# Will this change to a Trainium2 kernel pass its check?

The kernel runs 4 model parts in a row (falcon, t5enc, olmo, t5dec) on the 8 cores of one Trainium2 chip. It is written with Tile and Bass and kept as a source tree under src/, which a build step joins into one file. The check builds it, runs it in the instruction-level simulator with the race detector on, and compares the outputs with a reference. The source before the change passes.

## The change

~~~diff
--- a/src/t5dec/config.py
+++ b/src/t5dec/config.py
@@ -25,7 +25,7 @@
 )
 UNITS_B = ("V2 X0", "V3 G0 K4")
 UNITS_C = ("K5", "K6 V4 V5 K7")
-UNITS_X = ("v6 w6", "v7 w7", "", "")
-WARM_MIX2, WARM_U2 = 13, 7
+UNITS_X = ("v6", "w6", "v7", "w7")
+WARM_MIX2 = 10
 DOWN_AHEAD, DOWN_BEHIND = (0, 1, 2), (3, 4, 5, 6, 7)
 
--- a/src/t5dec/cross.py
+++ b/src/t5dec/cross.py
@@ -86,22 +86,21 @@
     ps[1] = cross_scores(st, 1)
     for par in range(2):
         cross_max(st, 1, par, ps[1][par])
+    cross_transpose(st, 0, 0)
+    cross_evacuate(st, 0, 0, 0)
+    cross_transpose(st, 0, 1)
+    cross_evacuate(st, 0, 1, 0)
+    for par in range(2):
         cross_exp(st, 1, par, ps[1][par])
-    cross_transpose(st, 0, 0)
-    cross_evacuate(st, 0, 0)
     units(st, UNITS_X[1])
-    cross_transpose(st, 0, 1)
-    cross_evacuate(st, 0, 1)
+    cross_mix(st, 0, 0)
     units(st, UNITS_X[2])
-    cross_transpose(st, 1, 0)
-    cross_evacuate(st, 1, 0)
-    cross_mix(st, 0, 0)
+    cross_mix(st, 0, 1)
     units(st, UNITS_X[3])
-    cross_mix(st, 0, 1)
-    cross_transpose(st, 1, 1)
-    cross_evacuate(st, 1, 1, 5)
-    cross_mix(st, 1, 0)
     send(0, cross_mixed(st, 0))
-    cross_mix(st, 1, 1)
+    for par in range(2):
+        cross_transpose(st, 1, par)
+        cross_evacuate(st, 1, par)
+        cross_mix(st, 1, par)
     send(1, cross_mixed(st, 1))
 
--- a/src/t5dec/ffn.py
+++ b/src/t5dec/ffn.py
@@ -1,19 +1,19 @@
 from src.common.config import ACTF, ALU, F32, KD, P
-from src.t5dec.config import T
+from src.t5dec.config import T, half
 def ffn_banks(st):
     for n in range(5):
         st.t[f"ffps{n}"] = st.bank("ff", [P, 2, T], n=n)
     st.t["ffup4"] = st.bank("ff_up", [P, T])
 def ffn_part(st, n, which):
     return st.t["ffup4"][:] if (n, which) == (4, 1) else st.t[f"ffps{n}"][:, which, :]
-def ffn_matmuls(st, n, u_all, slots):
+def ffn_matmuls(st, n, u_all, a):
     for which, name in enumerate(("wg", "wu")):
-        for k in slots:
+        for k in range(KD):
             w = st.t[f"{name}{k // 4}"][:].rearrange("p k (q n) -> p k n q", n=5)
-            first = k == 0 and (which == 0 or n == 4)
-            last = k == KD - 1 and (which == 1 or n == 4)
-            u = u_all[:, 8 * (k % 2) + k // 2, :]
-            st.sum(ffn_part(st, n, which), [(w[:, k % 4, n, :], u)], start=first, stop=last)
+            first = (a, k) == (0, 0) and (which == 0 or n == 4)
+            last = (a, k) == (1, KD - 1) and (which == 1 or n == 4)
+            pair = (w[:, k % 4, n, :], u_all[:, a, k, :])
+            st.sum(ffn_part(st, n, which)[:, half(a)], [pair], start=first, stop=last, skip_group_check=True)
 def ffn_hidden(st, n, rsb):
     nc = st.nc
     gs, gl, us = (st.tile(f"{name}{n}", [P, T], F32) for name in ("gs", "gl", "us"))
--- a/src/t5dec/plan.py
+++ b/src/t5dec/plan.py
@@ -17,7 +17,7 @@
 BANKS = dict(
     g_a=5, hT=(4, 5), qsT=2, rsb1=5, ksT=3, ss=(2, 3), vs=1, ss_r=4, ss_p=5, ss_m=4,
     v=0, xs=5, g_c=5, g_m=4, o=(2, 3), o_row=4,
-    qc=(2, 3), rs2=1, cs=((4, 6), (2, 4)), cs_p=((1, 6), (1, 2)), cs_m=(7, 3), cs_x=(0, 6), co=(2, 4), co_row=5,
+    qc=(2, 3), rs2=1, cs=((4, 6), (2, 4)), cs_p=((1, 6), (1, 2)), cs_m=(7, 3), cs_x=(0, 6), co=(2, 3), co_row=5,
     x2n=(0, 1), ff=(2, 4, 5, 6, 7), ff_up=3, rs3=0, rsb3=1, down=(0, 1),
 )
 UNIT_BANKS = (0, 1)
--- a/src/t5dec/project.py
+++ b/src/t5dec/project.py
@@ -1,6 +1,6 @@
 from src.common.config import ACTF, ALU, F32, P
 from src.common.norms import token_squares
-from src.t5dec.config import T
+from src.t5dec.config import HALF, T, half
 def gained_residual(st, name, res, gain):
     out = st.tile(name, [P, 2, T], F32)
     for m in range(2):
@@ -24,6 +24,19 @@
         nc.vector.tensor_tensor(out=xT[:, m, :], in0=ps[m][:], in1=res[:, m, :], op=ALU.add)
         nc.scalar.activation(out=sq[:, m, :], in_=xT[:, m, :], func=ACTF.Square)
     return xT, sq
+def project_half(st, a, weight, x, res, resg, gain):
+    nc, tokens = st.nc, half(a)
+    cols = st.t[weight][:].rearrange("p k (q m) -> p k m q", m=2)
+    ps, u = st.bank("co", [P, 2, HALF], n=a), st.tile(f"co_u{a}", [P, 2, HALF])
+    st.project(lambda m: ps[:, m, :], lambda k, m: cols[:, k, m, :], x)
+    for m in range(2):
+        nc.vector.scalar_tensor_tensor(
+            out=u[:, m, :], in0=ps[:, m, :], scalar=gain[:, m : m + 1], in1=resg[:, m, tokens], op0=ALU.mult, op1=ALU.add
+        )
+    xT = st.t["co_x"][:, :, tokens]
+    nc.vector.tensor_tensor(out=xT, in0=ps[:], in1=res[:, :, tokens], op=ALU.add)
+    nc.scalar.activation(out=st.t["co_sq"][:, :, tokens], in_=xT, func=ACTF.Square)
+    return u
 def square_row(st, name, sq):
     n = sq.shape[2]
     ps = st.bank(f"{name}_row", [1, n])
--- a/src/t5dec/stages.py
+++ b/src/t5dec/stages.py
@@ -6,13 +6,13 @@
 from src.common.program import Layer
 from src.common.stream import SMALL
 from src.t5dec.config import (
-    DOWN_AHEAD, DOWN_BEHIND, HALF, KF, RT, S, T, UNITS_B, UNITS_C, UNITS_OLMO, WARM_MIX2, WARM_U2, half,
+    DOWN_AHEAD, DOWN_BEHIND, HALF, KF, RT, S, T, UNITS_B, UNITS_C, UNITS_OLMO, WARM_MIX2,
 )
 from src.t5dec.cross import cross_attention
 from src.t5dec.ffn import down_matmuls, ffn_banks, ffn_hidden, ffn_matmuls
 from src.t5dec.memory import OWN_TILES, share_tiles, units
 from src.t5dec.plan import UNIT_BANKS, ffn, first_loads, mem, plan, square, w_down
-from src.t5dec.project import gained_residual, project_residual, residual_by_token, square_row
+from src.t5dec.project import gained_residual, project_half, project_residual, residual_by_token, square_row
 from src.t5dec.selfatt import (
     act_copy, broadcast_tokens, dve_scaled, self_mix, self_probT, self_qk, self_scores, self_softmax, self_v,
     token_inv_rms, x_scales, x_squares, x_transposed,
@@ -42,15 +42,14 @@
 def load_behind_x(st):
     st.stream.load(square(st, "wv") + square(st, "wo") + square(st, "wcq"), gate=st.prog.next_x.rows)
 def landing_zones(st):
-    names = ("mix1_all", "u1_all", "u2_all")
-    st.mix1_all, st.u1_all, st.u2_all = (st.tile(name, [P, KD, T]) for name in names)
-    st.mix2_all = st.tile("mix2_all", [P, 2, KD, HALF])
+    st.mix1_all, st.u1_all = (st.tile(name, [P, KD, T]) for name in ("mix1_all", "u1_all"))
+    st.mix2_all, st.u2_all = (st.tile(name, [P, 2, KD, HALF]) for name in ("mix2_all", "u2_all"))
     st.rows1, st.rows2 = (st.tile(name, [N_CORES, T], F32) for name in ("rows1", "rows2"))
     st.arriving = [st.mix1_all, st.u1_all, st.rows1, st.mix2_all, st.u2_all, st.rows2]
     st.ex.land(*st.arriving)
     st.ex.reuse("own0", "own1", "y0", "y1", "own_y", "part0", "part03")
 def flat(t):
-    return t[:].rearrange("p k t -> p (k t)")
+    return t[:].rearrange("p k t -> p (k t)") if len(t.shape) == 3 else t[:]
 def eight_slots(t, n):
     return flat(t)[:, 1024 * n : 1024 * n + 1024]
 def self_attention(st, last_fold, last_sums, last_scales, last_rows):
@@ -93,18 +92,19 @@
     units(st, UNITS_C[1])
     st.ex.settle("shared")
 def cross(st):
-    cross_attention(st, st.u1_all, st.rows1, lambda a, mix2: st.ex.exchange(
-        f"mix2{a}", st.mix2_all[:, a].rearrange("p k t -> p (k t)"), flat(mix2), SPREAD, group="sends"
-    ))
+    def send(name, land, a, src):
+        st.ex.exchange(f"{name}{a}", flat(land[:, a]), flat(src), SPREAD, group="sends")
+    cross_attention(st, st.u1_all, st.rows1, lambda a, mix2: send("mix2", st.mix2_all, a, mix2))
     st.ex.reuse("mem0", "mem1")
-    st.keep_warm(WARM_MIX2, 3)
-    send_u2 = lambda m, u: st.ex.exchange(f"u2{m}", eight_slots(st.u2_all, m), u[:, m, :], SPREAD, group="sends")
-    parts = [(half(a), lambda k, a=a: st.mix2_all[:, a, k, :]) for a in range(2)]
-    x2, sq2 = project_residual(st, "co", "wco", parts, st.x1, st.x1g, st.t["g_m"], send_u2)
+    x2, sq2 = st.tile("co_x", [P, 2, T], F32), st.tile("co_sq", [P, 2, T])
+    for a in range(2):
+        mixed = lambda k, a=a: st.mix2_all[:, a, k, :]
+        send("u2", st.u2_all, a, project_half(st, a, "wco", mixed, st.x1, st.x1g, st.t["g_m"]))
+        if a == 0:
+            st.keep_warm(WARM_MIX2, 5)
     st.ex.exchange("q2", st.rows2[:], square_row(st, "co", sq2)[:], ROWS, group="sends")
     st.x2n = residual_by_token(st, x2)
     st.stream.load(w_down(st, DOWN_BEHIND), after=st.copied, desc=SMALL)
-    st.keep_warm(WARM_U2, 3)
 def feed_forward(st, stores):
     st.hid_all = st.tile("hid_all", [P, KF, T])
     st.outg = st.tile("outg", [P, N_CORES, CW])
@@ -112,17 +112,13 @@
     st.ex.reuse("part1", "self", "u1", "q1", "mix20", "mix21")
     st.ex.land(st.hid_all, st.outg)
     ffn_banks(st)
-    even, odd = list(range(0, KD, 2)), list(range(1, KD, 2))
-    ffn_matmuls(st, 0, st.u2_all, even)
-    ffn_matmuls(st, 1, st.u2_all, even)
+    for n in range(5):
+        ffn_matmuls(st, n, st.u2_all, 0)
     rs3 = token_inv_rms(st, "rs3", st.rows2)
-    ffn_matmuls(st, 0, st.u2_all, odd)
-    rsb = broadcast_tokens(st, "rsb3", rs3)
     for n in range(5):
-        if n == 1:
-            ffn_matmuls(st, n, st.u2_all, odd)
-        elif n > 1:
-            ffn_matmuls(st, n, st.u2_all, even + odd)
+        ffn_matmuls(st, n, st.u2_all, 1)
+        if n == 0:
+            rsb = broadcast_tokens(st, "rsb3", rs3)
         hid = ffn_hidden(st, n, rsb)
         st.ex.exchange(f"h{n}", eight_slots(st.hid_all, n), hid[:], SPREAD, group="sends")
     dps = [st.bank("down", [P, P], n=h) for h in range(2)]
~~~

## Review

The change splits the cross output projection by token halves and reorders the cross attention. How does src/t5dec/cross.py build its transposes, exponentials, mixes and banks before the change?

~~~text
$ cat -n src/t5dec/cross.py | sed -n '1,80p'
1	from src.common.attention import exponents, keys_first, over_sums
2	from src.common.config import ALU, BF16, F32, N_CORES, P, block
3	from src.common.norms import inv_rms
4	from src.common.pe import split_copy
5	from src.t5dec.config import EPS, HALF, HD, S, UNITS_X, half
6	from src.t5dec.memory import units
7	def cross_q(st, a, u_all):
8	    ps = st.bank("qc", [P, 2, HALF], n=a)
9	    st.project(lambda m: ps[:, m, :], lambda k, m: st.t["wcq"][:, k, block(m)], lambda k: u_all[:, k, half(a)])
10	    q = st.tile(f"qcT{a}", [P, 2, HALF])
11	    st.nc.scalar.copy(q[:], ps[:])
12	def cross_scale(st, rows8):
13	    ps = st.bank("rs2", [P, 2])
14	    for pair in range(2):
15	        for a in range(2):
16	            out = ps[HALF * pair : HALF * pair + HALF, a : a + 1]
17	            st.sum(out, [(rows8[:, half(a)], st.const.onesf[0:N_CORES, 0:1])], start=a == 0, stop=a == 1)
18	    rs = inv_rms(st, "rs2", ps[:], EPS, 2)
19	    for name, factor in (("scale2", 0.125), ("scale2n", -0.125)):
20	        scale = st.tile(name, [P, 2], F32)
21	        st.nc.vector.tensor_scalar(out=scale[:], in0=rs[:], scalar1=factor, scalar2=None, op0=ALU.mult)
22	def cross_scores(st, a):
23	    ps = [st.bank("cs", [P, S], n=(a, par)) for par in range(2)]
24	    for chunk in range(2):
25	        cols = slice(512 * chunk, 512 * chunk + 512)
26	        for pair in range(2):
27	            for par in range(2):
28	                rows = slice(HD * par, HD * par + HD)
29	                out = ps[par][HALF * pair : HALF * pair + HALF, cols]
30	                st.sum(out, [(st.t[f"qcT{a}"][rows, pair, :], st.t["kT"][rows, pair, cols])])
31	    return ps
32	def cross_max(st, a, par, ps):
33	    col = slice(2 * a + par, 2 * a + par + 1)
34	    junk = st.t["hT"][:].rearrange("p k t -> p (k t)")[:, 0:S]
35	    st.nc.vector.tensor_scalar(
36	        out=junk, in0=ps[:], scalar1=st.t["scale2n"][:, a : a + 1], scalar2=3.0e38, op0=ALU.mult, op1=ALU.min,
37	        accum_out=st.t["cs_bias"][:, col],
38	    )
39	def cross_exp(st, a, par, ps):
40	    col = slice(2 * a + par, 2 * a + par + 1)
41	    prob = st.tile(f"cs_p{2 * a + par}", [P, S])
42	    scale, bias = st.t["scale2"][:, a : a + 1], st.t["cs_bias"][:, col]
43	    exponents(st.nc, prob[:], ps[:], scale, bias=bias, accum_out=st.t["cs_sum"][:, col])
44	def cross_transpose(st, a, par):
45	    prob = st.t[f"cs_p{2 * a + par}"]
46	    ps = st.t[f"cs_pps{a}{par}"] = st.bank("cs_p", [P, 8, P], BF16, n=(a, par))
47	    keys_first(st.nc, ps[:], prob, st.const.ident[:])
48	def cross_evacuate(st, a, par, dve=8):
49	    ps = st.t[f"cs_pps{a}{par}"]
50	    pT = st.tile(f"cs_pT{2 * a + par}", [P, 8, P])
51	    split_copy(st.nc, pT, ps, dve)
52	def cross_mix(st, a, par):
53	    if par == 0:
54	        st.t[f"cs_mps{a}"] = st.bank("cs_m", [P, 2, HD], n=a)
55	    pT, mps = st.t[f"cs_pT{2 * a + par}"], st.t[f"cs_mps{a}"]
56	    for rt in range(8):
57	        for pair in range(2):
58	            rows, h = slice(HALF * pair, HALF * pair + HALF), 2 * pair + par
59	            one = (pT[:, rt, rows], st.t["v"][:, rt, HD * h : HD * h + HD])
60	            st.sum(mps[rows, par, :], [one], start=par == 0 and rt == 0, stop=par == 1 and rt == 7)
61	def cross_mixed(st, a):
62	    nc = st.nc
63	    sums, mps = st.t["cs_sum"][:, 2 * a : 2 * a + 2], st.t[f"cs_mps{a}"]
64	    mixed = st.tile(f"cs_mixed{a}", [P, 2, HD])
65	    over_sums(nc, mixed[:], mps[:], sums, st.tile(f"cs_rinv{a}", [P, 2], F32)[:], 2, HD)
66	    ps = st.bank("cs_x", [P, 2, HALF], n=a)
67	    cols = mixed[:].rearrange("p r e -> p (r e)").rearrange("p (c m) -> p m c", m=2)
68	    for pair in range(2):
69	        rows = slice(HALF * pair, HALF * pair + HALF)
70	        for m in range(2):
71	            st.sum(ps[rows, m, :], [(cols[:, m, :], st.const.ident[:, rows])], start=m == 0, stop=m == 1)
72	    out = st.tile(f"cs_mix{a}", [P, 2, HALF])
73	    nc.vector.tensor_copy(out=out[:], in_=ps[:])
74	    return out
75	def cross_attention(st, u_all, rows8, send):
76	    for name in ("bias", "sum"):
77	        st.tile(f"cs_{name}", [P, 4], F32)
78	    cross_q(st, 0, u_all)
79	    cross_scale(st, rows8)
80	    ps = {0: cross_scores(st, 0)}
~~~

Lines 1 to 74 showed the builders. The change runs cross_mix(0, 0) before UNITS_X[2] and UNITS_X[3]. What do unit names v6, w6, v7 and w7 build in src/t5dec/memory.py?

~~~text
$ cat -n src/t5dec/memory.py | sed -n '1,60p'
1	from src.common.config import BF16, CW, KD, P, block
2	from src.common.order import run
3	from src.common.pe import split_copy, turn_slots
4	from src.common.routes import to_sibling
5	from src.t5dec.config import RT
6	from src.t5dec.selfatt import gains, own_x_columns
7	OWN_TILES = RT // 2
8	def transpose_mem(st, n, *at):
9	    banks = [st.prog.arena.bank(f"mem{n}_b{bank}", bank, [P, 8, P], BF16) for bank in at]
10	    turn_slots(st.nc, banks, st.t[f"mem{n}"][:], st.const.ident[:])
11	    memT = st.tile(f"memT{n}", [P, KD, P])
12	    for part, ps in enumerate(banks):
13	        split_copy(st.nc, memT[:, block(part, 8), :], ps, 5)
14	def share_tiles(st):
15	    st.ex.land(*(st.tile(f"memT{n}", [P, KD, P]) for n in range(OWN_TILES, RT)))
16	    ends = lambda n, q: (st.t[f"memT{m}"][:, block(q, KD // 4), :] for m in (n, OWN_TILES + n))
17	    moves = [(f"mem{n // 2}", *ends(n, q)) for n in range(OWN_TILES) for q in range(4)]
18	    st.ex.send(to_sibling(moves), "shared", forget=True)
19	    for n in range(OWN_TILES // 2):
20	        st.ex.arrive(f"mem{n}")
21	def mem_slot(st, j, k):
22	    return st.t[f"memT{j}"][:, k, :]
23	def unit_bank(st, name, shape, at):
24	    return st.prog.arena.bank(f"{name}_b{at[0]}", at[0], shape) if at else st.unit_banks.next(shape, name=name)
25	def k_unit(st, j, *at):
26	    ps = unit_bank(st, f"kps{j}", [P, 2, P], at)
27	    for part in range(2):
28	        for ct in range(2):
29	            st.project(
30	                lambda m: ps[:, m, :], lambda k, m: st.t["wck"][:, k, block(m)], lambda k: mem_slot(st, j, k), ms=[ct],
31	                ks=range(8 * part, 8 * part + 8), start=(part, ct) == (0, 0), stop=(part, ct) == (1, 1),
32	            )
33	    st.copies.append(st.nc.scalar.copy(st.t["kT"][:, :, P * j : P * j + P], ps[:]))
34	def v_unit(st, j, *at, parts=(0, 1), evacuate=None):
35	    if parts == (0, 1):
36	        st.t[f"vps{j}"] = unit_bank(st, f"vps{j}", [P, CW], at)
37	    elif 0 in parts:
38	        st.t[f"vps{j}"] = st.bank("v", [P, CW])
39	    ps = st.t[f"vps{j}"]
40	    slots = range(0 if 0 in parts else KD // 2, KD if 1 in parts else KD // 2)
41	    st.sum(ps[:], ((mem_slot(st, j, k), st.t["wcv"][:, k, :]) for k in slots), start=0 in parts, stop=1 in parts)
42	    if 1 in parts:
43	        out = st.t["v"][:, j, :]
44	        st.copies.append(st.nc.vector.tensor_copy(out, ps[:]) if evacuate == "dve" else st.nc.scalar.copy(out, ps[:]))
45	def units(st, order):
46	    st.copies = []
47	    def small_gains(_):
48	        gains(st, "g_c", [P, 2], "o (q k) -> o k q")
49	        gains(st, "g_m", [P, 2], "o (q k) -> o k q")
50	    run(order, {
51	        "T": lambda j, *at: transpose_mem(st, j, *at),
52	        "K": lambda j, *at: k_unit(st, j, *at),
53	        "V": lambda j, *at: v_unit(st, j, *at),
54	        "v": lambda j: v_unit(st, j, parts=(0,), evacuate="dve"),
55	        "w": lambda j: v_unit(st, j, parts=(1,), evacuate="dve"),
56	        "A": lambda _: gains(st, "g_a", [P, KD], "o (p k) -> o k p"),
57	        "X": lambda _: own_x_columns(st),
58	        "G": small_gains,
59	    })
60	    return st.copies
~~~

The unit builder in memory.py decides what a letter and digit mean; the lists are in config. What do src/t5dec/config.py lines 1 to 30 set for units, RT and the token halves?

~~~text
$ cat -n src/t5dec/config.py | sed -n '1,30p'
1	from src.common.config import ALL8, CW, N_CORES, P
2	T = 128
3	S = 1024
4	HD = 64
5	HL = CW // HD
6	FF = 5120
7	FL = FF // N_CORES
8	KF = FF // P
9	RT = S // P
10	EPS = 1e-06
11	HALF = T // 2
12	def half(a):
13	    return slice(HALF * a, HALF * a + HALF)
14	def input_shard_spec():
15	    cols = (None, ALL8)
16	    return {
17	        "w_q": cols, "w_k": cols, "w_v": cols, "w_o": cols, "w_cq": cols, "w_ck": cols, "w_cv": cols, "w_co": cols,
18	        "w_gate": cols, "w_up": cols, "w_down": cols, "mem": ("hbm", None), "g_c": (ALL8,), "g_m": (ALL8,),
19	    }
20	UNITS_OLMO = dict(
21	    squares="T0.5.7 T1.4.6 T2.5.7",
22	    mixed="K0.6 K1.7",
23	    rows="T3.4.5 K2.6 K3.4",
24	    last="A0 V0.3 V1.1",
25	)
26	UNITS_B = ("V2 X0", "V3 G0 K4")
27	UNITS_C = ("K5", "K6 V4 V5 K7")
28	UNITS_X = ("v6 w6", "v7 w7", "", "")
29	WARM_MIX2, WARM_U2 = 13, 7
30	DOWN_AHEAD, DOWN_BEHIND = (0, 1, 2), (3, 4, 5, 6, 7)
~~~

memory.py line 44 issues the copy into slot j of v in the w unit, yet the change calls cross_mix(0, 0) before w7, while cross.py lines 56 to 60 read all eight row tiles. Does src/common/order.py run units at once, in the given order?

~~~text
$ cat -n src/common/order.py | sed -n '1,27p'
1	from contextlib import contextmanager
2	import concourse.bass as bass
3	from concourse import mybir
4	def behind(tc, later, earlier, reason):
5	    sync = mybir.DependencyInfo(mybir.DependencyClass.Sync, mybir.DependencyReason.DATA)
6	    later = later.ins if isinstance(later, bass.BassInstruction) else later
7	    tc.add_manual_dep(later, earlier.ins.name, sync, reason=reason)
8	def unordered(tc, later, earlier, reason):
9	    tc.declare_no_dep(later.ins, earlier, reason=reason)
10	def see(engine, aps):
11	    return engine.keepalive_nop([engine.lower_ap(ap) for ap in aps])
12	class Relay:
13	    def __init__(self, tc):
14	        self.tc, self.nc = tc, tc.nc
15	        self.sems = {name: tc.alloc_semaphore(f"relay_{name}") for name in ("pe", "act", "dve", "mul")}
16	    @contextmanager
17	    def section(self, name, done):
18	        by_sem = {(self.sems[count], value): tiles for (count, value), tiles in done.items()}
19	        with self.tc.tile_critical(name=name, done=by_sem):
20	            yield self
21	    def step(self, count, inst):
22	        inst.then_inc(self.sems[count], 1)
23	    def wait(self, engine, count, value):
24	        engine.wait_ge(self.sems[count], value)
25	def run(script, steps):
26	    for word in script.split():
27	        steps[word[0]](*map(int, word[1:].split(".")))
~~~

order.py line 27 runs words at once, so w7 follows both mixes of half 0. This is to be matched with library behaviour on an unwritten region. Which lines of bass_interp.py treat memory, such as NaN fill or ownership?

~~~text
$ grep -rnE '(?i)poison|nan_fill|fill_nan|np\.nan|initialized|uninitialised|owner|shadow' lib/concourse/bass_interp.py
(library or docs, not printed)
~~~

The lines pointed at bass_interp.py line 2868, a docstring that puts a shadow-init step before the race replay for pending cross-worker RDMA messages, and at mark_initialized_by_host on line 4568. Which library lines check reads against that initialised record?

~~~text
$ grep -rnE '(?i)shadow.init|init_shadow|_initialized|check_init|ReadBefore|read_check|InterpMem|invalidate' lib/concourse
(library or docs, not printed)
~~~

The grep pointed to class PyInterpMemory in bass_interp_rust.pyi line 884. What do its lines 875 to 945 say about reads of bytes that the owning tensor has not written?

~~~text
$ cat -n lib/concourse/bass_interp_rust.pyi | sed -n '875,945p'
(library or docs, not printed)
~~~

The stub showed an SBUF shadow memory per core, with a flag to ignore data errors, but not the check. Where in lib/concourse is ShadowMemory defined?

~~~text
$ grep -rnE 'ShadowMemory|ignore_data_errors' lib/concourse
(library or docs, not printed)
~~~

The grep pointed to bass_interp_rust.pyi lines 444 to 446 for the simulator's shadow. What does the simulator's shadow hold for each byte?

~~~text
$ cat -n lib/concourse/bass_interp_rust.pyi | sed -n '436,485p'
(library or docs, not printed)
~~~

The stub's lines 461 to 464 say that, while check_uninitialized_reads is on (the default), a read raises if its bytes were unwritten or came from a write through another tensor. How does src/common/program.py build keep_warm and banks, whose warming bank moves to 5?

~~~text
$ cat -n src/common/program.py | sed -n '1,59p'
1	from contextlib import contextmanager
2	from src.common.arena import Arena, Banks, size_of
3	from src.common.config import BF16, F32, P
4	from src.common.constants import Constants
5	from src.common.exchange import Exchange
6	from src.common.order import Relay
7	from src.common.pe import keep_warm
8	from src.common.stream import Load, Stream
9	class Program:
10	    def __init__(self, tc, ins, outs, sbuf, psum):
11	        self.tc, self.nc, self.ins, self.outs = tc, tc.nc, ins, outs
12	        self.arena = Arena(sbuf, psum)
13	        self.stream, self.exchange, self.relay = Stream(tc), Exchange(tc), Relay(tc)
14	        self.const = Constants(tc.nc, self.arena)
15	        self.next_x = None
16	        self._pids = {}
17	    def pid(self, engine):
18	        if engine.engine not in self._pids:
19	            self._pids[engine.engine] = engine.partition_id()
20	        return self._pids[engine.engine]
21	@contextmanager
22	def program(tc, ins, outs):
23	    with (
24	        tc.sbuf_pool(name="arena", bufs=1) as sbuf,
25	        tc.psum_pool(name="banks", bufs=1) as psum,
26	        tc.manual_schedule(),
27	    ):
28	        prog = Program(tc, ins, outs, sbuf, psum)
29	        yield prog
30	        prog.exchange.close()
31	class Layer:
32	    def __init__(self, prog, name, plan):
33	        self.prog, self.name, self.plan = prog, name, plan
34	        self.tc, self.nc, self.const = prog.tc, prog.nc, prog.const
35	        self.stream, self.ex, self.relay = prog.stream, prog.exchange, prog.relay
36	        self.ins = {k[len(name) + 1 :]: v for k, v in prog.ins.items() if k.startswith(name + "_")}
37	        self.t = {}
38	    def tile(self, name, shape, dtype=BF16, **how):
39	        self.t[name] = self.prog.arena.tile(self.plan, name, shape, dtype, **how)
40	        return self.t[name]
41	    def tiles(self, name, count, shape, dtype=BF16, **how):
42	        return [self.tile(f"{name}{n}", shape, dtype, **how) for n in range(count)]
43	    def filled(self, name, shape, src, out=None, **how):
44	        tile = self.tile(name, shape, **how)
45	        return Load(tile, src, out and out(tile))
46	    def filled_parts(self, name, count, shape, src, key=None):
47	        place = lambda n: {} if key is None else dict(key=key, plus=n * size_of(shape, BF16))
48	        return [self.filled(f"{name}{n}", shape, src(n), **place(n)) for n in range(count)]
49	    def bank(self, name, shape, dtype=F32, n=()):
50	        index = self.plan.banks[name]
51	        self.plan.asked.add(("bank", name))
52	        for one in (n,) if isinstance(n, int) else n:
53	            index = index[one]
54	        return self.prog.arena.bank(f"{name}_b{index}", index, shape, dtype)
55	    def banks(self, order):
56	        return Banks(self.prog.arena, order)
57	    def keep_warm(self, n, bank):
58	        ps = self.prog.arena.bank(f"warm_b{bank}", bank, [P, 512])
59	        keep_warm(self.nc, n, ps[:], self.const.zeros)
~~~

program.py line 26 uses a manual schedule, so emission order likely holds, and line 58 makes a warm bank. The order under manual_schedule is one side; the other hazard is the changed feed forward. What do lines 1 to 34 of src/t5dec/ffn.py show about the bank and start flags that the new halves share?

~~~text
$ cat -n src/t5dec/ffn.py | sed -n '1,34p'
1	from src.common.config import ACTF, ALU, F32, KD, P
2	from src.t5dec.config import T
3	def ffn_banks(st):
4	    for n in range(5):
5	        st.t[f"ffps{n}"] = st.bank("ff", [P, 2, T], n=n)
6	    st.t["ffup4"] = st.bank("ff_up", [P, T])
7	def ffn_part(st, n, which):
8	    return st.t["ffup4"][:] if (n, which) == (4, 1) else st.t[f"ffps{n}"][:, which, :]
9	def ffn_matmuls(st, n, u_all, slots):
10	    for which, name in enumerate(("wg", "wu")):
11	        for k in slots:
12	            w = st.t[f"{name}{k // 4}"][:].rearrange("p k (q n) -> p k n q", n=5)
13	            first = k == 0 and (which == 0 or n == 4)
14	            last = k == KD - 1 and (which == 1 or n == 4)
15	            u = u_all[:, 8 * (k % 2) + k // 2, :]
16	            st.sum(ffn_part(st, n, which), [(w[:, k % 4, n, :], u)], start=first, stop=last)
17	def ffn_hidden(st, n, rsb):
18	    nc = st.nc
19	    gs, gl, us = (st.tile(f"{name}{n}", [P, T], F32) for name in ("gs", "gl", "us"))
20	    hid = st.tile(f"hid{n}", [P, T])
21	    nc.vector.tensor_tensor(out=gs[:], in0=ffn_part(st, n, 0), in1=rsb[:], op=ALU.mult)
22	    nc.scalar.activation(out=gl[:], in_=gs[:], func=ACTF.Gelu_apprx_tanh)
23	    up, other = (gl[:], ffn_part(st, n, 1)) if n == 4 else (ffn_part(st, n, 1), gl[:])
24	    nc.vector.tensor_tensor(out=us[:], in0=up, in1=rsb[:], op=ALU.mult)
25	    nc.vector.tensor_tensor(out=hid[:], in0=other, in1=us[:], op=ALU.mult)
26	    return hid
27	def down_matmuls(st, n, ps, hid_all):
28	    order = [(s, h) for s in range(8) for h in range(2)]
29	    if n == 4:
30	        order.sort(key=lambda sh: sh[1])
31	    for s, h in order:
32	        k = 5 * s + n
33	        one = (hid_all[:, 8 * n + s, :], st.t[f"wd{k // 5}"][:, k % 5, P * h : P * h + P])
34	        st.sum(ps[h][:], [one], start=n == 0 and s == 0, stop=n == 4 and s == 7)
~~~

ffn.py line 13 starts a gate and up bank once. What do the docs say manual_schedule does with emission order?

~~~text
$ grep -rnE manual_schedule docs
(library or docs, not printed)
~~~

The docs, 02-tile.md line 184, say that inside a manual_schedule region opened without engines= each engine keeps the written order, and that Tile still adds the waits for data. Slot 7 of v is thus unwritten when cross_mix(0, 0) reads it. Does the check stop on that read?

## Verdict

1. The change splits UNITS_X into v6, w6, v7, w7 and interleaves units with the half 0 mixes; it also splits the co projection, u2 and the ffn sums by token halves.
2. Before: UNITS_X[1] finished v7 and w7 ahead of cross_mix(0, 0), so slot 7 of v was written.
3. Now: w6 precedes cross_mix(0, 0), but v7 follows it and w7 follows cross_mix(0, 1). cross.py 56 to 59 reads rt 0 to 7; memory.py 42 to 44 writes slot 7 of v in the w unit. The unit lists in config.py 20 to 28 give V0 to V5 and then 6 and 7, so slot 7 has no earlier writer. order.py 25 to 27 runs words at once, and program.py 26 with the Tile docs keeps the written order on each engine. Waits cannot help: the write comes later, so it waits for the read.
4. ShadowMemory (bass_interp_rust.pyi 461 to 464) by default raises on a read of unwritten or another tensor's bytes.
5. Bank 5 for warming (program.py 58 makes a fresh warm bank) and the ffn start flags (ffn.py 13 starts a gate and up bank once) likely hold.
6. Step 3 weighs most: bad read in the first mix.

Forecast: bad read.

## The check

~~~text
tile_stack_falcon_t5_olmo_t5dec.py: 50 modules, 3321 lines
E   concourse.bass_interp.WorkerFailure: Worker process crashed during simulation: 1 (exit code 1), 2 (exit code 1), 4 (exit code 1), 5 (exit code 1), 6 (exit code 1), 7 (exit code 1), 8 (exit code 1)
E   Worker 1 raised RuntimeError: Attempt to read data for sbuf tensor v_17108 (id: 384) accessed memory that's potentially conflicting with
E     - w_d1_11722 (debug: Some(OpDebugInfo(OpDebugInfoData { op_name: None, tensorizer_id: None, filename: Some("tile_stack_falcon_t5_olmo_t5dec.py"), lineno: Some(105), bass_funcname: Some("common_arena__Arena.tile"), kernel_name: Some("test_tile_stack_falcon_t5_olmo_t5dec:timed_kernel/t5enc_stages__start"), 
E    [len(self.mem_ids) = 629]
E   caused by RuntimeError: in instruction I-24010: OpDebugInfo(OpDebugInfoData { op_name: None, tensorizer_id: None, filename: Some("tile_stack_falcon_t5_olmo_t5dec.py"), lineno: Some(371), bass_funcname: Some("common_pe__accumulate"), kernel_name: Some("test_tile_stack_falcon_t5_olmo_t5dec:timed_kernel/t5dec_stages__cross"), 
E   (The other workers' errors are in this exception's `raised`, and on stderr.)
1 failed
~~~

## Finding the cause

The check stopped on v, instruction I-24010 in t5dec stage cross, over bytes of w_d1. The build passed. Do the other crashed workers name the same tensor, or some second fault in check.log?

~~~text
$ grep -rnE 'raised |Attempt to read|RuntimeError: Attempt|potentially|uninitialized|RaceCondition|SemaphoreRace' check.log
37:RuntimeError: Attempt to read data for sbuf tensor v_17108 (id: 384) accessed memory that's potentially conflicting with
57:RuntimeError: Attempt to read data for sbuf tensor v_17108 (id: 384) accessed memory that's potentially conflicting with
77:RuntimeError: Attempt to read data for sbuf tensor v_17108 (id: 384) accessed memory that's potentially conflicting with
97:RuntimeError: Attempt to read data for sbuf tensor v_17108 (id: 384) accessed memory that's potentially conflicting with
117:RuntimeError: Attempt to read data for sbuf tensor v_17108 (id: 384) accessed memory that's potentially conflicting with
137:RuntimeError: Attempt to read data for sbuf tensor v_17108 (id: 384) accessed memory that's potentially conflicting with
157:RuntimeError: Attempt to read data for sbuf tensor v_17108 (id: 384) accessed memory that's potentially conflicting with
174:E   Worker 1 raised RuntimeError: Attempt to read data for sbuf tensor v_17108 (id: 384) accessed memory that's potentially conflicting with
~~~

The messages tell which tensors were misread. How does src/t5dec now place UNITS_X against the mixes of half 0 and half 1?

~~~text
$ grep -rnE 'UNITS_X|cross_mix\(|cross_exp\(st|cross_transpose\(st|cross_evacuate\(st|send\(' src/t5dec
src/t5dec/stages.py:95:    def send(name, land, a, src):
src/t5dec/stages.py:97:    cross_attention(st, st.u1_all, st.rows1, lambda a, mix2: send("mix2", st.mix2_all, a, mix2))
src/t5dec/stages.py:102:        send("u2", st.u2_all, a, project_half(st, a, "wco", mixed, st.x1, st.x1g, st.t["g_m"]))
src/t5dec/cross.py:5:from src.t5dec.config import EPS, HALF, HD, S, UNITS_X, half
src/t5dec/cross.py:39:def cross_exp(st, a, par, ps):
src/t5dec/cross.py:44:def cross_transpose(st, a, par):
src/t5dec/cross.py:48:def cross_evacuate(st, a, par, dve=8):
src/t5dec/cross.py:52:def cross_mix(st, a, par):
src/t5dec/cross.py:84:        cross_exp(st, 0, par, ps[0][par])
src/t5dec/cross.py:85:    units(st, UNITS_X[0])
src/t5dec/cross.py:89:    cross_transpose(st, 0, 0)
src/t5dec/cross.py:90:    cross_evacuate(st, 0, 0, 0)
src/t5dec/cross.py:91:    cross_transpose(st, 0, 1)
src/t5dec/cross.py:92:    cross_evacuate(st, 0, 1, 0)
src/t5dec/cross.py:94:        cross_exp(st, 1, par, ps[1][par])
src/t5dec/cross.py:95:    units(st, UNITS_X[1])
src/t5dec/cross.py:96:    cross_mix(st, 0, 0)
src/t5dec/cross.py:97:    units(st, UNITS_X[2])
src/t5dec/cross.py:98:    cross_mix(st, 0, 1)
src/t5dec/cross.py:99:    units(st, UNITS_X[3])
src/t5dec/cross.py:100:    send(0, cross_mixed(st, 0))
src/t5dec/cross.py:102:        cross_transpose(st, 1, par)
src/t5dec/cross.py:103:        cross_evacuate(st, 1, par)
src/t5dec/cross.py:104:        cross_mix(st, 1, par)
src/t5dec/cross.py:105:    send(1, cross_mixed(st, 1))
src/t5dec/config.py:28:UNITS_X = ("v6", "w6", "v7", "w7")
src/t5dec/project.py:23:        send(m, u)
src/t5dec/memory.py:18:    st.ex.send(to_sibling(moves), "shared", forget=True)
~~~

The seven printed error blocks in check.log name v alone and no race, and cross.py lines 95 to 99 place UNITS_X[1], a mix, UNITS_X[2], a mix, UNITS_X[3]. Does writing slots 6 and 7 of v before line 96 let the changed kernel pass?

The message names a read of SBUF tensor v_17108 in a matmul issued by accumulate, in the t5dec stage cross, whose bytes were last written through w_d1 and not through v. cross_mix reads v for all eight rt (cross.py 56 to 59). Line 28 of config.py in the change, UNITS_X = ("v6", "w6", "v7", "w7"), puts v7 at cross.py 97 and w7 at 99, after cross_mix(st, 0, 0) at 96 and cross_mix(st, 0, 1) at 98. w7 issues the copy into v slot 7 (memory.py 42 to 44), so at line 96 slot 7 still holds the older bytes. The later write waits for the earlier reads, so no wait could mend it. The source before the change ran v6 w6 and v7 w7 ahead of the first mix.

~~~diff
--- a/src/t5dec/config.py
+++ b/src/t5dec/config.py
@@ -25,7 +25,7 @@
 )
 UNITS_B = ("V2 X0", "V3 G0 K4")
 UNITS_C = ("K5", "K6 V4 V5 K7")
-UNITS_X = ("v6", "w6", "v7", "w7")
+UNITS_X = ("v6 w6", "v7 w7", "", "")
 WARM_MIX2 = 10
 DOWN_AHEAD, DOWN_BEHIND = (0, 1, 2), (3, 4, 5, 6, 7)
 
~~~

The read of v likely finds all eight slots written, since w6 and w7 now precede cross_mix(0, 0) at line 96. The reordered exponentials, the halved co projection and the halved ffn sums stay, and the check likely passes; the output values of the halves are the remaining risk.

~~~text
tile_stack_falcon_t5_olmo_t5dec.py: 50 modules, 3321 lines
Relative error of output 0 in the simulator: 4.741e-03
Relative error of output 1 in the simulator: 6.374e-03
Relative error of output 2 in the simulator: 7.225e-03
Relative error of output 3 in the simulator: 8.225e-03
1 passed
~~~

## Why

The change set UNITS_X in src/t5dec/config.py to v6, w6, v7, w7 and moved the mixes in src/t5dec/cross.py. Together these put w7, whose unit issues the copy into slot 7 of tile v (src/t5dec/memory.py, 42 to 44), behind cross_mix(0, 0) and cross_mix(0, 1), although cross_mix reads all eight slots. The check stopped on a read of v potentially conflicting with w_d1. The message names no slot; slot 7 follows from the source order. Restoring "v6 w6", "v7 w7", "", "" was the patch's only edit, and that run passed. It moved w6, v7 and w7 together, so it does not isolate w7, though w6 stood ahead of cross_mix(0, 0) in both runs. In these runs, the kernel failed with w7 behind the first cross_mix and passed with w6 and w7 both ahead of it.

Read before the verdict: src/t5dec/cross.py:1-80, src/t5dec/memory.py:1-60, src/t5dec/config.py:1-30, src/common/order.py:1-27, lib/concourse/bass_interp_rust.pyi:875-945, lib/concourse/bass_interp_rust.pyi:436-485, src/common/program.py:1-59, src/t5dec/ffn.py:1-34.
